# Will this change to a Trainium2 kernel pass its check?

The kernel runs 3 model parts in a row (pe, gru, lumina) on the 8 cores of one Trainium2 chip. It is written with Tile and Bass and kept as a source tree under src/, which a build step joins into one file. The check builds it, runs it in the instruction-level simulator with the race detector on, and compares the outputs with a reference. The source before the change passes.

## The change

~~~diff
--- /dev/null
+++ b/src/common/first.py
@@ -0,0 +1,19 @@
+from concourse import mybir
+from concourse.libnrt import get_dma_mask_from_physical, logical_to_physical_core_id
+from concourse.replica_groups import CoreAddress
+from src.common.exchange import ALL
+CORES, NODE = 8, 128
+def route(core):
+    rank = core % CORES
+    there = logical_to_physical_core_id(core - rank, 0)
+    return rank, CoreAddress.from_physical(there), get_dma_mask_from_physical(logical_to_physical_core_id(core, 0), there)
+def to_first(tc, sends, wholes):
+    total = len(sends) * sum(bin(route(core)[2]).count("1") for core in range(CORES))
+    with tc.collective(replica_groups=ALL, shared_outs=wholes, sems=1, stream="outputs") as cc:
+        for arm in tc.SwitchCoreId([mybir.EngineType.Pool], n=NODE):
+            rank, first, mask = route(arm.logical)
+            for place, source in sends:
+                cc.remote_dma(place(rank), source, remote_sem=cc.sems[0], pid=first.pnc, routing_id=first.rid, dma_engine_mask=mask)
+            if rank == 0:
+                cc.wait_inc(cc.sems[0], total, acquire=wholes)
+
--- a/src/gru/out.py
+++ b/src/gru/out.py
@@ -41,8 +41,10 @@
 def buffer(nc):
     return nc.dram_tensor("y1_all", [c.STEPS * 128, c.D], BF)
 def sends(t, buf):
-    out = [(buf[0:512, :], t["gyp"][:, :], "R (t i) f -> S (t R i) f", {"t": 4})]
+    rows = buf[:, :].rearrange("(t r i) f -> r t i f", t=c.STEPS, r=8)
+    out = [(lambda rank: rows[rank, 0:4], t["gyp"][:, :])]
     for g in range(2):
-        out.append((buf[512:768, c.OUT_W * g : c.OUT_W * g + c.OUT_W], t["gyl"][32 * g : 32 * g + 32, :], "R (t i) f -> S (t R i) f", {"t": 2}))
+        cols = slice(c.OUT_W * g, c.OUT_W * g + c.OUT_W)
+        out.append((lambda rank, cols=cols: rows[rank, 4:6, :, cols], t["gyl"][32 * g : 32 * g + 32, :]))
     return out
 
--- a/src/pe/out.py
+++ b/src/pe/out.py
@@ -3,9 +3,11 @@
 def buffers(nc):
     return nc.dram_tensor("y0_g", [c.ROWS - c.FIRST, c.D], BF), nc.dram_tensor("y0_e", [c.FIRST, c.D], BF)
 def sends_g(t, buf):
-    return [(buf[:, :], t["y_g"][:, :], "R (t i) f -> S (t R i) f", {"t": 6})]
+    place = lambda rank: buf[:, :].rearrange("(t r i) f -> r t i f", t=6, r=8)[rank]
+    return [(place, t["y_g"][:, :])]
 def sends_e(t, buf):
-    return [(buf[:, :], t["y_e"][:, :], "R (n m) f -> S (R m) (n f)", {"n": 2})]
+    place = lambda rank: buf[:, :].rearrange("(r m) (n f) -> r n m f", r=8, n=2)[rank]
+    return [(place, t["y_e"][:, :])]
 def store(nc, bufs, out, here):
     return (nc.sync.dma_start(out=out[c.FIRST :, :], in_=bufs[0][:, :], cond=here),
             nc.sync.dma_start(out=out[0 : c.FIRST, :], in_=bufs[1][:, :], cond=here))
--- a/src/schedule.py
+++ b/src/schedule.py
@@ -1,6 +1,7 @@
 from src.common import exchange, order
 from src.common.arena import BF, Arena
 from src.common.consts import Consts
+from src.common.first import to_first
 from src.common.stream import Stream
 from src.gru import out as gru_out
 from src.gru import section as gru_section
@@ -38,10 +39,10 @@
     every = mod.gather(tc, t)
     mlp_section.section(tc, a, t, k, ins, stream, tk, every)
     y0, y1 = pe_out.buffers(nc), gru_out.buffer(nc)
-    exchange.publish(tc, pe_out.sends_g(t, y0[0]), [y0[0][:, :]])
+    to_first(tc, pe_out.sends_g(t, y0[0]), [y0[0][:, :]])
     exchange.gather(tc, t["hn_all"][:, :, :, :], t["hn_own"][:, :, :], "R p q i -> S p R q i", hold=True,
                     body=lambda: gru_section.section(tc, a, t, k, ins, stream, tk, every))
-    exchange.publish(tc, pe_out.sends_e(t, y0[1]) + gru_out.sends(t, y1), [y0[1][:, :], y1[:, :]])
+    to_first(tc, pe_out.sends_e(t, y0[1]) + gru_out.sends(t, y1), [y0[1][:, :], y1[:, :]])
     sections.attend(tc, a, t, k, stream, tk)
     exchange.scatter(tc, [(t["lrecv"][:, :, :, :], t["lsend"][:, :, :, :])], "R p n S i -> S p n R i")
     sections.project(tc, a, t, k, stream, tk)
~~~

## Review

The change replaces exchange.publish with a new to_first in src/schedule.py, where each core sends with remote_dma to rank 0 and rank 0 alone calls wait_inc. What does the existing src/common/exchange.py do for publish, gather and scatter, and on which streams and semaphores?

~~~text
$ cat -n src/common/exchange.py | sed -n '1,80p'
1	ALL = [list(range(8))]
2	def nothing():
3	    return None
4	def scatter(tc, pairs, pattern="R p S f -> S p R f", body=nothing):
5	    with tc.collective(replica_groups=ALL, shared_outs=[r for r, _ in pairs], sems=len(pairs)) as cc:
6	        made = body()
7	        for (recv, send), sem in zip(pairs, cc.sems):
8	            n = cc.remote_dma_broadcast_einops(recv, send, remote_sem=sem, rearrange=pattern)
9	            cc.wait_inc(sem, n, acquire=[recv])
10	    return made
11	def gather(tc, recv, send, pattern="R p f -> S p R f", hold=False, body=nothing):
12	    with tc.collective(replica_groups=ALL, shared_outs=[recv], sems=1) as cc:
13	        body()
14	        n = cc.remote_dma_broadcast_einops(recv, send, remote_sem=cc.sems[0], repeat=pattern)
15	        return cc.wait_inc(cc.sems[0], n, acquire=[recv], block_collective=hold)
16	def publish(tc, sends, wholes, stream="outputs"):
17	    with tc.collective(replica_groups=ALL, shared_outs=wholes, sems=1, stream=stream) as cc:
18	        n = 0
19	        for recv, send, pattern, sizes in sends:
20	            n += cc.remote_dma_broadcast_einops(recv, send, remote_sem=cc.sems[0], repeat=pattern, sizes=sizes)
21	        cc.wait_inc(cc.sems[0], n, acquire=wholes)
~~~

In src/common/exchange.py lines 16 to 21, publish broadcasts on the stream it is given (by default "outputs") with one semaphore, and every core announces the summed count with wait_inc. Line 12 and line 5 open gather and scatter with no stream named. What does src/schedule.py put around the two changed exchanges, and where are y0 and y1 read?

~~~text
$ cat -n src/schedule.py | sed -n '1,80p'
1	from src.common import exchange, order
2	from src.common.arena import BF, Arena
3	from src.common.consts import Consts
4	from src.common.stream import Stream
5	from src.gru import out as gru_out
6	from src.gru import section as gru_section
7	from src.gru.plan import PLAN as GRU_PLAN
8	from src.lumina import mod, sections
9	from src.lumina import out as l_out
10	from src.lumina.plan import EARLY as LUMINA_EARLY
11	from src.lumina.plan import PLAN as LUMINA_PLAN
12	from src.pe import attention_true_max, back, front, load, mlp_section, qkv
13	from src.pe import out as pe_out
14	from src.pe.plan import PLAN as PE_PLAN
15	def run(tc, ins, outs):
16	    nc = tc.nc
17	    pid = nc.sync.partition_id()
18	    a = Arena(nc)
19	    k = Consts(tc, a)
20	    t = a.place(PE_PLAN)
21	    a.place(LUMINA_EARLY)
22	    a.place(GRU_PLAN)
23	    a.place(LUMINA_PLAN)
24	    load.own_rows(nc, t, ins, nc.scalar.partition_id())
25	    nc.vector.memset(t["ones"][:, :], 1.0)
26	    nc.vector.memset(t["V"][:, :, 64:128], 1.0)
27	    k.early(nc)
28	    qkv.frame(nc, t)
29	    stream = Stream(tc)
30	    def before_mix():
31	        tk = front.section(tc, a, t, k, ins, stream)
32	        tc.no_sync_barrier()
33	        attention_true_max.again(tc, a, t, k)
34	        k.late(nc)
35	        return tk
36	    tk = exchange.scatter(tc, [(t["recv_g"][:, :, :], t["send_g"][:, :, :]), (t["recv_e"][:, :, :], t["send_e"][:, :, :])], body=before_mix)
37	    back.section(tc, a, t, k, ins, stream, tk)
38	    every = mod.gather(tc, t)
39	    mlp_section.section(tc, a, t, k, ins, stream, tk, every)
40	    y0, y1 = pe_out.buffers(nc), gru_out.buffer(nc)
41	    exchange.publish(tc, pe_out.sends_g(t, y0[0]), [y0[0][:, :]])
42	    exchange.gather(tc, t["hn_all"][:, :, :, :], t["hn_own"][:, :, :], "R p q i -> S p R q i", hold=True,
43	                    body=lambda: gru_section.section(tc, a, t, k, ins, stream, tk, every))
44	    exchange.publish(tc, pe_out.sends_e(t, y0[1]) + gru_out.sends(t, y1), [y0[1][:, :], y1[:, :]])
45	    sections.attend(tc, a, t, k, stream, tk)
46	    exchange.scatter(tc, [(t["lrecv"][:, :, :, :], t["lsend"][:, :, :, :])], "R p n S i -> S p n R i")
47	    sections.project(tc, a, t, k, stream, tk)
48	    arrived = exchange.gather(tc, t["lh2_all"][:, :, :, :], t["lh2_own"][:, :, :], "R p q i -> S p R q i")
49	    for store in (*pe_out.store(nc, y0, outs[0], pid == 0), nc.sync.dma_start(out=outs[1][:, :], in_=y1[:, :], cond=pid == 0)):
50	        order.behind(tc, store, arrived, "output stores run beside lumina's MLP, not beside its exchanges")
51	    sections.feed_forward(tc, a, t, k, stream, tk)
52	    exchange.scatter(tc, [(t["lpr"][:, u, :], t[f"lps{u}"][:, :]) for u in range(2)], "R (S i) f -> S (R i) f")
53	    sections.finish(tc, a, t, k)
54	    l_out.send(tc, t)
55	    l_out.store(nc, t, outs[2])
~~~

src/schedule.py lines 41, 44 and 49 to 50 show the two exchanges and the output stores, which are conditional on pid == 0 and placed behind the gather of lh2_all. Hazards to settle: the increment count against total, semaphore reuse between exchanges, and waits inside a switch on Pool. Where does the library define these pieces?

~~~text
$ grep -rnE 'def (remote_dma|remote_dma_broadcast_einops|wait_inc|SwitchCoreId|collective|get_dma_mask_from_physical|logical_to_physical_core_id|from_physical|_remote_dma\w*|wait_remote\w*)\b' lib/concourse
(library or docs, not printed)
~~~

The definition list pointed to lib/concourse/tile.py line 2266 for collective. What does the collective do at entry with stream, sems and shared_outs, and which signals hold back the next taker of the slot?

~~~text
$ cat -n lib/concourse/tile.py | sed -n '2266,2345p'
(library or docs, not printed)
~~~

Lines 2266 to 2322 of lib/concourse/tile.py show slot bookkeeping; the allocation starts at 2324. How do the slot ring and the entry barrier work, that is, what keeps the next collective from reusing a semaphore?

~~~text
$ cat -n lib/concourse/tile.py | sed -n '2345,2424p'
(library or docs, not printed)
~~~

Lines 2361 to 2369 of lib/concourse/tile.py ask for alternate_barrier_sems when transfers do not tie all cores to each other; to_first ties cores to rank 0 alone and leaves the option off. The definition list pointed to lib/concourse/tile.py line 2623 for SwitchCoreId. What does SwitchCoreId do with the slot counts of its arms?

~~~text
$ cat -n lib/concourse/tile.py | sed -n '2615,2694p'
(library or docs, not printed)
~~~

Lines 2643 to 2648 of lib/concourse/tile.py show that the join evens out slot counts. The hazards are the barrier signal of the second outputs exchange, met by the first wait, and the count. Which library lines use remote_dma with a count, and by how much does each engine of a mask raise a semaphore?

~~~text
$ grep -rnE '\.remote_dma\(|bit_count\(\)|bin\(.*mask.*count|per engine in|def remote_sem_inc|one per engine|InstRemoteDMA\b' lib/concourse
(library or docs, not printed)
~~~

The grep pointed to bit counts of masks as increments, for example lib/concourse/kernels/custom_comms/square_exchange.py lines 339 to 362, which matches total. The other open hazard is the barrier of stream "outputs", which two loosely tied exchanges share. Which library lines deal with barrier signals that count for an earlier barrier, and with the checks for alternate barriers or transfers that tie cores?

~~~text
$ grep -rnE 'alternate_barrier_sems|SemaphoreRace|[Ss]emaphore race|RaceOnSemaphore|class .*Race' lib/concourse
(library or docs, not printed)
~~~

The grep pointed to lib/concourse/tile.py line 619 for the shared barrier set. How does the class text from 600 describe the barrier and the order across streams?

~~~text
$ cat -n lib/concourse/tile.py | sed -n '606,685p'
(library or docs, not printed)
~~~

Lines 618 to 630 of lib/concourse/tile.py say that successive collectives with equal replica groups, stream and alternate_barrier_sems use the same barrier semaphores (with the option set, two sets by turns; those that an entry keeps are excepted), and that a core's next ready signal comes after its own receives of the collective before. The same file went on at line 2424 with the ready signal. Which accesses and waits does the ready signal carry, and where is it placed on Pool?

~~~text
$ cat -n lib/concourse/tile.py | sed -n '2424,2503p'
(library or docs, not printed)
~~~

Lines 2477 to 2491 of lib/concourse/tile.py give the first signal high priority and, except on HBM pairs, the shared inputs and outputs. src/schedule.py lines 42 to 43 put the GRU section inside the gather of hn_all, which could tie the cores between the two outputs barriers. Which library lines say what the race detector demands of increments, waits and remote semaphores?

~~~text
$ grep -rnE '[Rr]ace detector.*(sem|signal|wait|increment|barrier)|(sem|signal|wait|increment|barrier).*[Rr]ace detector|could (also )?(be met|satisfy)|monotonic.*(race|ordered)|not ordered (after|with).*wait' lib/concourse
(library or docs, not printed)
~~~

The grep pointed to lib/concourse/kernels/custom_comms/integration.py lines 438 and 1675, which speak of a next signal that the detector rejects or cannot order. Under which condition does the detector reject a next signal?

~~~text
$ cat -n lib/concourse/kernels/custom_comms/integration.py | sed -n '425,450p'
(library or docs, not printed)
~~~

Lines 435 to 439 of lib/concourse/kernels/custom_comms/integration.py, on the hook of rdh_group_entry, say that the detector rejects the next signal on its semaphores unless what comes after the hook holds each core in the section until its whole group is past the hook. The Pool place of the second outputs signal was not shown. Does the check report a semaphore race on the barrier of stream "outputs"?

## Verdict

1. The change replaces two publish calls by sends to rank 0; rank 0 alone calls wait_inc.
2. Count: total is len(sends) times the summed mask bits; lib/concourse/kernels/custom_comms/square_exchange.py lines 359 to 362 add mask bits per send. The mask values were not read.
3. Slot: lib/concourse/tile.py lines 2645 to 2648 raise slots to the maximum over the arms at the join, so reads of y0 and y1 behind it wait on rank 0.
4. Barrier, the heaviest risk: both exchanges share the semaphores of stream "outputs" (tile.py lines 618 to 623). Before, each core received from all cores before its second ready signal, so each had passed the first barrier. Now cores 1 to 7 receive nothing, and lines 2363 to 2367 ask for alternate_barrier_sems, which src/common/first.py omits.
5. The gather of hn_all could order this, but it has another token (lines 623 to 625), and the second signal is high priority (lines 2480 to 2491), so it likely leaves before the GRU section. The Pool order stays open; integration.py lines 435 to 439 describe a rejected signal for the hook of rdh_group_entry, and the same likely applies here, as a semaphore race.

Forecast: semaphore race.

## The check

~~~text
tile_stack_pe_gru_lumina.py: 47 modules, 2064 lines
E   concourse.bass_interp.WorkerRaceCondition: Worker process crashed during simulation: 1 (exit code 1), 2 (exit code 1), 6 (exit code 1), 7 (exit code 1), 8 (exit code 1)
E   Worker 1 raised bass_rust.SemaphoreRace: core 5 (I-3923) increments semaphore 254:monotonic_254 from 18 to 20 and is ordered neither after Pool (I-2698)'s wait for it >= 16 nor after core 0 (I-2691) (incremented it to 2), core 5 (I-2691) (incremented it to 4), core 1 (I-2691) (incremented it to 6), core 4 (I-2691) (incremented it to 8), core 6 (I-2691) (incremented it to 10), core 7 (I-2691) (incremented it to 12), core 2 (I-2691) (incremented it to 14), core 3 (I-2691) (incremented it to 16), which that wait counted: on hardware it may land first and be what that wait saw instead.
E   (The other workers' errors are in this exception's `raised`, and on stderr.)
1 failed
~~~

## Finding the cause

The result names monotonic_254: the signal of core 5 from 18 to 20 is not ordered after the Pool wait for 16 on core 0, the count of the first round. src/schedule.py line 54 calls l_out.send from src/lumina. Does src/lumina/out.py publish on stream "outputs" too?

~~~text
$ cat -n src/lumina/out.py | sed -n '1,50p'
1	from src.common import exchange
2	from src.lumina import config as c
3	def send(tc, t):
4	    sends = [(t["lout"][:, :, c.W * g : c.W * g + c.W], t["ly"][32 * g : 32 * g + 32, :], "R (n i) f -> S (R i) n f", {"n": 2}) for g in range(4)]
5	    exchange.publish(tc, sends, [t["lout"][:, :, :]], None)
6	def store(nc, t, out):
7	    rows = out.rearrange("(n p) d -> p n d", n=2)
8	    nc.sync.dma_start(out=rows[:, 0, :], in_=t["lout"][:, 0, :])
9	    nc.scalar.dma_start(out=rows[:, 1, :], in_=t["lout"][:, 1, :])
~~~

An earlier grep pointed to lib/concourse/tile.py line 1998, a message on a stream used with and without alternate_barrier_sems. May a named stream take turns?

~~~text
$ cat -n lib/concourse/tile.py | sed -n '1905,1984p'
(library or docs, not printed)
~~~

Whether other collectives share the stream is decided by the full list of users. Which lines of src open a collective or name the stream?

~~~text
$ grep -rnE 'collective\(|publish\(|stream="|to_first\(|"outputs"|exchange\.(gather|scatter)' src
src/schedule.py:37:    tk = exchange.scatter(tc, [(t["recv_g"][:, :, :], t["send_g"][:, :, :]), (t["recv_e"][:, :, :], t["send_e"][:, :, :])], body=before_mix)
src/schedule.py:42:    to_first(tc, pe_out.sends_g(t, y0[0]), [y0[0][:, :]])
src/schedule.py:43:    exchange.gather(tc, t["hn_all"][:, :, :, :], t["hn_own"][:, :, :], "R p q i -> S p R q i", hold=True,
src/schedule.py:45:    to_first(tc, pe_out.sends_e(t, y0[1]) + gru_out.sends(t, y1), [y0[1][:, :], y1[:, :]])
src/schedule.py:47:    exchange.scatter(tc, [(t["lrecv"][:, :, :, :], t["lsend"][:, :, :, :])], "R p n S i -> S p n R i")
src/schedule.py:49:    arrived = exchange.gather(tc, t["lh2_all"][:, :, :, :], t["lh2_own"][:, :, :], "R p q i -> S p R q i")
src/schedule.py:53:    exchange.scatter(tc, [(t["lpr"][:, u, :], t[f"lps{u}"][:, :]) for u in range(2)], "R (S i) f -> S (R i) f")
src/common/first.py:10:def to_first(tc, sends, wholes):
src/common/first.py:12:    with tc.collective(replica_groups=ALL, shared_outs=wholes, sems=1, stream="outputs") as cc:
src/common/exchange.py:5:    with tc.collective(replica_groups=ALL, shared_outs=[r for r, _ in pairs], sems=len(pairs)) as cc:
src/common/exchange.py:12:    with tc.collective(replica_groups=ALL, shared_outs=[recv], sems=1) as cc:
src/common/exchange.py:16:def publish(tc, sends, wholes, stream="outputs"):
src/common/exchange.py:17:    with tc.collective(replica_groups=ALL, shared_outs=wholes, sems=1, stream=stream) as cc:
src/lumina/mod.py:29:    exchange.gather(tc, every[:, :, :], t["modv"][0:65:32, :], "R p f -> S R p f")
src/lumina/out.py:5:    exchange.publish(tc, sends, [t["lout"][:, :, :]], None)
~~~

src/lumina/out.py line 5 passes None as stream, and the grep over src shows to_first as the user of "outputs" in the changed schedule, at lines 42 and 45. Lines 1905 to 1984 of lib/concourse/tile.py show part of the stream bookkeeping and no refusal of turns in a named stream. Do two separate barrier sets cure the race?

The message names semaphore monotonic_254: the signal of core 5 (I-3923), which raises it from 18 to 20, is not ordered after Pool's wait for 16 (I-2698), which eight signals of 2 meet. The first signals are I-2691. src/common/first.py line 12 opens both collectives of src/schedule.py lines 42 and 45 on stream "outputs", so they likely share this barrier semaphore. In src/common/exchange.py line 21 each core announced arrivals from all cores, and its next ready signal on that stream waited for them. In to_first all sends go to rank 0 and rank 0 alone calls wait_inc, so the other cores have no arrivals of these exchanges to wait for and can signal the second round before a slower core has met its first wait. The sends no longer tie every core to every other, and line 12 omits alternate_barrier_sems.

~~~diff
--- a/src/common/first.py
+++ b/src/common/first.py
@@ -9,7 +9,7 @@
     return rank, CoreAddress.from_physical(there), get_dma_mask_from_physical(logical_to_physical_core_id(core, 0), there)
 def to_first(tc, sends, wholes):
     total = len(sends) * sum(bin(route(core)[2]).count("1") for core in range(CORES))
-    with tc.collective(replica_groups=ALL, shared_outs=wholes, sems=1, stream="outputs") as cc:
+    with tc.collective(replica_groups=ALL, shared_outs=wholes, sems=1, stream="outputs", alternate_barrier_sems=True) as cc:
         for arm in tc.SwitchCoreId([mybir.EngineType.Pool], n=NODE):
             rank, first, mask = route(arm.logical)
             for place, source in sends:
~~~

The check likely passes: the two collectives take two sets of barrier semaphores in turn, so the second round's signals no longer land on the semaphore of the first wait. The remaining risk is an order of the sends or the counts that the race hid until now.

~~~text
tile_stack_pe_gru_lumina.py: 47 modules, 2064 lines
Relative error of output 0 in the simulator: 3.132e-03
Relative error of output 1 in the simulator: 4.552e-03
Relative error of output 2 in the simulator: 4.995e-03
1 passed
~~~

## Why

In the changed src/common/first.py every send goes to rank 0 and rank 0 alone calls wait_inc, so neither to_first exchange gave cores 1 to 7 an arrival to wait for, whereas in publish each core announced arrivals from all eight. The failing run raised SemaphoreRace on monotonic_254: core 5's increment from 18 to 20 was ordered neither after core 0's Pool wait for 16 nor after the eight increments it counted. With alternate_barrier_sems=True on the "outputs" collectives as the sole edit, the check passed. No message names monotonic_254 as the barrier of "outputs", and the runs do not isolate where Pool placed the second signal.

In these runs, two "outputs" collectives without alternate_barrier_sems held when every core announced arrivals from all cores, failed when rank 0 alone announced them, and then held with alternate_barrier_sems=True.

Read before the verdict: src/common/exchange.py:1-80, src/schedule.py:1-80, lib/concourse/tile.py:2266-2345, lib/concourse/tile.py:2345-2424, lib/concourse/tile.py:2615-2694, lib/concourse/tile.py:606-685, lib/concourse/tile.py:2424-2503, lib/concourse/kernels/custom_comms/integration.py:425-450.
